# Will this change to a Trainium2 kernel pass its check?

The kernel runs 3 model parts in a row (vith, stable3, phimoe) on the 8 cores of one Trainium2 chip. It is written with Tile and Bass and kept as a source tree under src/, which a build step joins into one file. The check builds it, runs it in the instruction-level simulator with the race detector on, and compares the outputs with a reference. The source before the change passes.

## The change

~~~diff
--- a/src/common/sems.py
+++ b/src/common/sems.py
@@ -15,7 +15,7 @@
     "r_in0", "r_in1", "r_in2", "r_in3", "r_m",
     "r_n1", "r_n2", "r_h", "r_b", "r_res",
     "r_y00", "r_y01", "r_y02", "r_y10", "r_y11", "r_y20", "r_y21",
-    "t_mix", "t_h2", "t_n", "t_h", "t_y", "t_cr",
+    "t_mix", "t_h20", "t_h2", "t_n", "t_h", "t_y", "t_cr",
     "t_p0", "t_p1", "t_p2", "t_q0", "t_q1", "t_m",
     "cr0", "cr2", "hello",
 )
--- a/src/schedule.py
+++ b/src/schedule.py
@@ -7,7 +7,7 @@
 from src.vith import order as vith
 def settle(k):
     s, pool = k.s, k.pool
-    vith_sends = (s.t_mix, 2), (s.t_h2, 4), (s.t_n, 2), (s.t_p0, 2), (s.t_p1, 2), (s.t_p2, 2)
+    vith_sends = (s.t_mix, 2), (s.t_h20, 1), (s.t_h2, 3), (s.t_n, 2), (s.t_p0, 2), (s.t_p1, 2), (s.t_p2, 2)
     other_sends = (s.t_q0, 4), (s.t_q1, 4), (s.t_h, 1), (s.t_m, 1), (s.t_y, 9), (s.t_cr, 3), (s.hello, 1)
     for sem, n in vith_sends + other_sends:
         pool.wait_ge(sem, SENT * n)
--- a/src/vith/load.py
+++ b/src/vith/load.py
@@ -45,7 +45,7 @@
     for i in range(2):
         load(k, f"w_o{i}", k.t.w_o[:, i * 5 : i * 5 + 5], w[:, i * 5 : i * 5 + 5])
 def third(k):
-    k.sp.wait_ge(k.s.t_mix, 2 * SENT)
-    load(k, "w_up", k.t.w_up[:], k.ins["vith_w_up"].rearrange("(p j) n -> p j n", p=128))
-    load(k, "w_down", k.t.w_down[:], k.ins["vith_w_down"].rearrange("(p j) n -> p j n", p=128))
+    for n, sem, sent in (("w_up", k.s.t_mix, 2), ("w_down", k.s.t_h20, 1)):
+        k.sp.wait_ge(sem, sent * SENT)
+        load(k, n, getattr(k.t, n)[:], k.ins[f"vith_{n}"].rearrange("(p j) n -> p j n", p=128))
 
--- a/src/vith/mlp.py
+++ b/src/vith/mlp.py
@@ -3,12 +3,12 @@
 from src.common.stream import N
 from src.common.types import FN
 from src.vith.config import HID, KT
-from src.vith.norm2 import first_group
+from src.vith.norm2 import BY_ACT, first_group
 def hidden(k, g):
     return (k.t.hid0, k.t.hid1)[g % 2]
 def part(k, m):
     return ((k.t.part0[:], k.s.t_p0), (k.t.part1[:], k.s.t_p1), (k.t.part2[:], k.s.t_p2))[m % 3]
-def up(k, g, u, f, a, d, i=None):
+def up(k, g, u, f, a, i=None, held=None):
     s, T, pe = k.s, k.t, k.pe
     cols = slice(0, 256) if g else slice(i * 128, i * 128 + 128)
     ps = k.pa[a % 2][:, 0, cols]
@@ -18,8 +18,8 @@
         pe.wait_ge(s.ld[N["w_up"] % 16], 16 * (N["w_up"] // 16 + 1))
     pe.wait_ge(s.a_free, max(a - 1, 0))
     for j in range(KT):
-        if g == f == 0 and j in (0, 4):
-            pe.wait_ge(*((s.d_free, d) if j else (s.a_free, a)))
+        if g == f == 0 and j in (0, BY_ACT[i]):
+            pe.wait_ge((s.a_free, s.d_free)[j > 0], held[j > 0])
         tokens = T.all2[:, u, :, j].rearrange("p r i q -> p i r q") if g else first_group(k)[:, j, cols]
         op = pe.matmul(ps, T.w_up[:, j, f::HID], tokens, start=j == 0, stop=j == KT - 1)
     op.then_inc(s.a_full, 1)
--- a/src/vith/norm2.py
+++ b/src/vith/norm2.py
@@ -6,6 +6,7 @@
 from src.common.types import FN, OP
 from src.vith.config import GROUPS
 ROWS = slice(0, 96)
+BY_ACT = (4, 2)
 def part(k, n, cols, after_d):
     k.dve.wait_ge(k.s.d_free, after_d)
     return norm.part(k, n, k.t.x1[:], ROWS, 1280, range(cols.start // 320, cols.stop // 320))
@@ -40,8 +41,8 @@
 def send_first(k, n):
     s, lo = k.s, 32 * GROUPS[0]
     k.pool.wait_ge(s.n_xn, n + 1)
-    for i, recv in enumerate((s.r_h20, s.r_h20b)):
-        push(k, k.t.h2r[:, i], k.t.h2[lo + 16 * i : lo + 16 * i + 16, :], recv, s.t_h2, repeat="R p n -> S (R p) n")
+    for i, (recv, sent) in enumerate(((s.r_h20, s.t_h20), (s.r_h20b, s.t_h2))):
+        push(k, k.t.h2r[:, i], k.t.h2[lo + 16 * i : lo + 16 * i + 16, :], recv, sent, repeat="R p n -> S (R p) n")
 def send(k, after_a, after_d):
     s, T = k.s, k.t
     k.pool.wait_ge(s.a_free, after_a)
@@ -55,10 +56,10 @@
     pe.wait_ge((s.r_h20, s.r_h20b)[i], GAIN)
     out = first_group(k)[:, :, i * 128 : i * 128 + 128]
     for js, eng, free, full, n, slot in (
-        (range(4), k.act, s.a_free, s.a_full, a, k.pa[a % 2]),
-        (range(4, 10), k.dve, s.d_free, s.d_full, d, k.pd[d % 2]),
+        (range(BY_ACT[i]), k.act, s.a_free, s.a_full, a, k.pa[a % 2]),
+        (range(BY_ACT[i], 10), k.dve, s.d_free, s.d_full, d, k.pd[d % 2]),
     ):
-        place = [slot[:, x // 4, x % 4 * 128 : x % 4 * 128 + 128] for x in range(6)]
+        place = [slot[:, x // 4, x % 4 * 128 : x % 4 * 128 + 128] for x in range(8)]
         pe.wait_ge(free, max(n - 1, 0))
         for ps, j in zip(place, js):
             op = pe.matmul(ps, T.h2r[:, i, j::10], T.eye[:], start=True, stop=True)
--- a/src/vith/order.py
+++ b/src/vith/order.py
@@ -152,21 +152,24 @@
     finish.give_credit(k, g, d)
     return d
 def mlp_groups(k, a, d, y0):
-    held = []
-    for i in range(2):
-        if i:
-            a, d = norm2.first_columns(k, 1, a, d)
+    blocks, held = (a, d), []
+    for i in range(2):
         for f in range(HID):
-            a = mlp.up(k, 0, GROUPS[0], f, a, d, i)
-            if (i, f) in ((0, 2), (1, 1), (1, 3)):
-                weights.combine(k, 4 + i + f // 3)
+            a = mlp.up(k, 0, GROUPS[0], f, a, i, blocks)
+            if i == 0 and f == 2:
+                a, d = second = norm2.first_columns(k, 1, a, d)
+            if i and f in (1, 3):
+                weights.combine(k, 4 + f // 2)
+        blocks = second
         held.append(a)
     phimoe_load.middle(k, a)
     for i in range(2):
         a, d = mlp.down(k, 0, i, a, d, held[i])
         mlp.send(k, 0, i, a, d)
+        if i == 0:
+            weights.combine(k, 6)
     for f in range(HID):
-        a = mlp.up(k, 1, GROUPS[1], f, a, d)
+        a = mlp.up(k, 1, GROUPS[1], f, a)
         if f % 2 == 0:
             weights.combine(k, 7 + f // 2)
     held = a
@@ -177,7 +180,7 @@
             finish.norm_group(k, 7, 0, d)
         sends.append((i, a, d))
     for f in range(HID):
-        a = mlp.up(k, 2, GROUPS[2], f, a, d)
+        a = mlp.up(k, 2, GROUPS[2], f, a)
         if f == 0:
             d = finish.flip_group(k, 7, 0, d)
             for i, *held in sends:
~~~

## Review

The change splits the t_h2 send semaphore, delays the w_down load until t_h20, moves tile splits between act and dve in first_columns, and reorders mlp_groups. This look asks what src/vith/norm2.py does in full before the change.

~~~text
$ cat -n src/vith/norm2.py | sed -n '1,80p'
1	from src.common import norm
2	from src.common.consts import col
3	from src.common.exchange import GAIN, push
4	from src.common.flip import blocks, flip
5	from src.common.stream import N
6	from src.common.types import FN, OP
7	from src.vith.config import GROUPS
8	ROWS = slice(0, 96)
9	def part(k, n, cols, after_d):
10	    k.dve.wait_ge(k.s.d_free, after_d)
11	    return norm.part(k, n, k.t.x1[:], ROWS, 1280, range(cols.start // 320, cols.stop // 320))
12	def rows(k, n, last):
13	    norm.root(k, n, ROWS, last)
14	    norm.center(k, n, k.t.x1[:], ROWS, k.t.h2[:])
15	def add_bias(k, n):
16	    s, T, pool = k.s, k.t, k.pool
17	    pool.wait_ge(s.ld[N["b_down"] % 16], 16 * (N["b_down"] // 16 + 1))
18	    pool.wait_ge(s.n_xn, n + 1)
19	    pool.tensor_tensor(T.x1[:], T.x1[:], T.b_down[:], OP.add).then_inc(s.xo, 1)
20	def columns(k, n, a, d):
21	    s, T, pe = k.s, k.t, k.pe
22	    pe.wait_ge(s.n_xn, n + 1)
23	    halves = blocks(k.pa[a % 2], 4, 96), blocks(k.pd[d % 2], 6, 96)
24	    pe.wait_ge(s.a_free, max(a - 1, 0))
25	    flip(k, halves[0], T.h2[:], ROWS, range(4), 10).then_inc(s.a_full, 1)
26	    pe.wait_ge(s.d_free, max(d - 1, 0))
27	    flip(k, halves[1], T.h2[:], ROWS, range(4, 10), 10).then_inc(s.d_full, 1)
28	    k.act.wait_ge(s.colf, 2)
29	    k.act.wait_ge(s.a_full, a + 1)
30	    k.dve.wait_ge(s.d_full, d + 1)
31	    for j in range(10):
32	        ps = (halves[0][:, j] if j < 4 else halves[1][:, j - 4]).rearrange("p (u i q) -> p u i q", u=3, i=2)
33	        if j < 4:
34	            op = k.act.activation(T.h2T[:, :, j], ps, FN.Identity, scale=col(k, "g_m", j), bias=col(k, "b_m", j))
35	        else:
36	            op = k.dve.tensor_scalar(T.h2T[:, :, j], ps, col(k, "g_m", j), col(k, "b_m", j), OP.mult, OP.add)
37	        if j in (3, 9):
38	            op.then_inc((s.a_free, s.d_free)[j == 9], 1)
39	    return a + 1, d + 1
40	def send_first(k, n):
41	    s, lo = k.s, 32 * GROUPS[0]
42	    k.pool.wait_ge(s.n_xn, n + 1)
43	    for i, recv in enumerate((s.r_h20, s.r_h20b)):
44	        push(k, k.t.h2r[:, i], k.t.h2[lo + 16 * i : lo + 16 * i + 16, :], recv, s.t_h2, repeat="R p n -> S (R p) n")
45	def send(k, after_a, after_d):
46	    s, T = k.s, k.t
47	    k.pool.wait_ge(s.a_free, after_a)
48	    k.pool.wait_ge(s.d_free, after_d)
49	    for u, recv in zip(GROUPS[1:], (s.r_h21, s.r_h22)):
50	        push(k, T.all2[:, u], T.h2T[:, u], recv, s.t_h2, repeat="R p j i q -> S p R j i q")
51	def first_group(k):
52	    return k.t.all2[:, GROUPS[0]].rearrange("p r j i q -> p (r j i q)").rearrange("p (j n) -> p j n", j=10)
53	def first_columns(k, i, a, d):
54	    s, T, pe = k.s, k.t, k.pe
55	    pe.wait_ge((s.r_h20, s.r_h20b)[i], GAIN)
56	    out = first_group(k)[:, :, i * 128 : i * 128 + 128]
57	    for js, eng, free, full, n, slot in (
58	        (range(4), k.act, s.a_free, s.a_full, a, k.pa[a % 2]),
59	        (range(4, 10), k.dve, s.d_free, s.d_full, d, k.pd[d % 2]),
60	    ):
61	        place = [slot[:, x // 4, x % 4 * 128 : x % 4 * 128 + 128] for x in range(6)]
62	        pe.wait_ge(free, max(n - 1, 0))
63	        for ps, j in zip(place, js):
64	            op = pe.matmul(ps, T.h2r[:, i, j::10], T.eye[:], start=True, stop=True)
65	        op.then_inc(full, 1)
66	        eng.wait_ge(full, n + 1)
67	        for ps, j in zip(place, js):
68	            if eng is k.act:
69	                op = eng.activation(out[:, j], ps, FN.Identity, scale=col(k, "g_m", j), bias=col(k, "b_m", j))
70	            else:
71	                op = eng.tensor_scalar(out[:, j], ps, col(k, "g_m", j), col(k, "b_m", j), OP.mult, OP.add)
72	        op.then_inc(free, 1)
73	    return a + 1, d + 1
~~~

norm2.py shows first_columns uses up to six places of a slot, with 8 after the change, and four pushes feed t_h2 before the change, two in send_first and two in send. This look asks how src/vith/order.py orders mlp_groups.

~~~text
$ cat -n src/vith/order.py | sed -n '100,179p'
100	            a = held = value_rows((2, 5)[n], a)
101	        d = lifted = attend.lift_part(k, n, d, scored)
102	        if n < 3:
103	            d = attend.row_max(k, n + 1, 1, d, cols)
104	        else:
105	            warm.keep_d(k, d, k.t.qkT[:, 0, :512], 2)
106	        a = attend.weights(k, n, 0, a, lifted)
107	        if n:
108	            d = attend.values(k, n - 1, d, held)
109	            if n == 2:
110	                out_proj.send_mix(k, 0, d)
111	        else:
112	            a = value_rows(3, a)
113	        if n < 3:
114	            d = scored = attend.row_max(k, n + 1, 2, d, cols)
115	        for j in range(1, 3):
116	            a = attend.weights(k, n, j, a, lifted)
117	            if n == 0 and j == 1:
118	                a = value_rows(4, a)
119	        held = a
120	    warm.keep_d(k, d, k.t.qkT[:, 0, :512], 5)
121	    d = attend.values(k, 3, d, held)
122	    return a, d
123	def owner(k, a, d):
124	    out_proj.send_mix(k, 1, d)
125	    warm.keep_d(k, d, k.t.qkT[:, 0, :512], 8)
126	    weights.combine(k, 0)
127	    a, d = out_proj.flip_mix(k, a, d)
128	    warm.keep_d(k, d, k.t.qkT[:, 0, :512], 2)
129	    after = a, d
130	    for j in range(1, 4):
131	        weights.combine(k, j)
132	    for cols in (slice(0, 640), slice(640, 960), slice(960, 1280)):
133	        d = out_proj.project(k, cols, d, *after)
134	        last = norm2.part(k, 6, cols, d)
135	    phimoe_load.first(k, d)
136	    norm2.rows(k, 6, last)
137	    norm2.send_first(k, 6)
138	    a = weights.bias(k, a)
139	    a, d = norm2.columns(k, 6, a, d)
140	    norm2.send(k, a, d)
141	    norm2.add_bias(k, 6)
142	    some = k.t.raw3[:, 0, 0].rearrange("p j c -> p (j c)")[:, :512]
143	    warm.keep_d(k, d, some, 12)
144	    warm.table(k, FN.Gelu_apprx_tanh)
145	    a, d = norm2.first_columns(k, 0, a, d)
146	    k.pe.wait_ge(k.s.a_free, a - 1)
147	    for _ in range(3):
148	        k.pe.matmul(k.pa[a % 2][:, 0, :], k.t.eye[:], some, start=True, stop=True)
149	    return a, d
150	def fold(k, g, d):
151	    d = finish.fold_group(k, g, d)
152	    finish.give_credit(k, g, d)
153	    return d
154	def mlp_groups(k, a, d, y0):
155	    held = []
156	    for i in range(2):
157	        if i:
158	            a, d = norm2.first_columns(k, 1, a, d)
159	        for f in range(HID):
160	            a = mlp.up(k, 0, GROUPS[0], f, a, d, i)
161	            if (i, f) in ((0, 2), (1, 1), (1, 3)):
162	                weights.combine(k, 4 + i + f // 3)
163	        held.append(a)
164	    phimoe_load.middle(k, a)
165	    for i in range(2):
166	        a, d = mlp.down(k, 0, i, a, d, held[i])
167	        mlp.send(k, 0, i, a, d)
168	    for f in range(HID):
169	        a = mlp.up(k, 1, GROUPS[1], f, a, d)
170	        if f % 2 == 0:
171	            weights.combine(k, 7 + f // 2)
172	    held = a
173	    sends = []
174	    for i in range(2):
175	        a, d = mlp.down(k, 1, i, a, d, held, None if i else lambda d: fold(k, 0, d))
176	        if i == 0:
177	            finish.norm_group(k, 7, 0, d)
178	        sends.append((i, a, d))
179	    for f in range(HID):
~~~

The four pushes on t_h2 and the act and dve split are known. This look asks how src/vith/mlp.py orders the up and down products and their waits.

~~~text
$ cat -n src/vith/mlp.py | sed -n '1,80p'
1	from src.common.consts import col
2	from src.common.exchange import GAIN, SENT, scatter_tile
3	from src.common.stream import N
4	from src.common.types import FN
5	from src.vith.config import HID, KT
6	from src.vith.norm2 import first_group
7	def hidden(k, g):
8	    return (k.t.hid0, k.t.hid1)[g % 2]
9	def part(k, m):
10	    return ((k.t.part0[:], k.s.t_p0), (k.t.part1[:], k.s.t_p1), (k.t.part2[:], k.s.t_p2))[m % 3]
11	def up(k, g, u, f, a, d, i=None):
12	    s, T, pe = k.s, k.t, k.pe
13	    cols = slice(0, 256) if g else slice(i * 128, i * 128 + 128)
14	    ps = k.pa[a % 2][:, 0, cols]
15	    if f == 0:
16	        if g:
17	            pe.wait_ge((s.r_h21, s.r_h22)[g - 1], GAIN)
18	        pe.wait_ge(s.ld[N["w_up"] % 16], 16 * (N["w_up"] // 16 + 1))
19	    pe.wait_ge(s.a_free, max(a - 1, 0))
20	    for j in range(KT):
21	        if g == f == 0 and j in (0, 4):
22	            pe.wait_ge(*((s.d_free, d) if j else (s.a_free, a)))
23	        tokens = T.all2[:, u, :, j].rearrange("p r i q -> p i r q") if g else first_group(k)[:, j, cols]
24	        op = pe.matmul(ps, T.w_up[:, j, f::HID], tokens, start=j == 0, stop=j == KT - 1)
25	    op.then_inc(s.a_full, 1)
26	    k.act.wait_ge(s.a_full, a + 1)
27	    k.act.activation(hidden(k, g)[:, f, cols], ps, FN.Gelu_apprx_tanh, bias=col(k, "b_up", f)).then_inc(s.a_free, 1)
28	    return a + 1
29	def down(k, g, i, a, d, after_a, between=None):
30	    s, T, pe = k.s, k.t, k.pe
31	    m = 2 * g + i
32	    room, sent = part(k, m)
33	    pe.wait_ge(s.ld[N["w_down"] % 16], 16 * (N["w_down"] // 16 + 1))
34	    for c in range(2):
35	        if c and between:
36	            d = between(d)
37	        eng, free, full, n, ring = ((k.act, s.a_free, s.a_full, a, k.pa), (k.dve, s.d_free, s.d_full, d, k.pd))[c]
38	        ps = ring[n % 2]
39	        pe.wait_ge(free, max(n - 1, 0))
40	        for h in range(2):
41	            lo = c * 640 + h * 320
42	            for f in range(HID):
43	                if c == h == 0:
44	                    pe.wait_ge(s.a_free, after_a - HID + 1 + f)
45	                op = pe.matmul(ps[:, h, :320], hidden(k, g)[:, f, i * 128 : i * 128 + 128], T.w_down[:, f, lo : lo + 320], start=f == 0, stop=f == HID - 1)
46	        op.then_inc(full, 1)
47	        eng.wait_ge(full, n + 1)
48	        if m >= 3:
49	            eng.wait_ge(sent, SENT * (m // 3))
50	        out = room[:, c * 640 : c * 640 + 640].rearrange("p (h n) -> p h n", h=2)
51	        (eng.copy if eng is k.act else eng.tensor_copy)(out, ps[:, :, :320]).then_inc(free, 1)
52	    return a + 1, d + 1
53	def send(k, g, i, after_a, after_d):
54	    s = k.s
55	    room, sent = part(k, 2 * g + i)
56	    if g == 2 and i == 0:
57	        k.pool.wait_ge(s.cr0, GAIN)
58	    k.pool.wait_ge(s.a_free, after_a)
59	    k.pool.wait_ge(s.d_free, after_d)
60	    scatter_tile(k, k.t.inbox[:, 1 - g % 2, i], room, (s.r_in0, s.r_in1)[g % 2], sent)
~~~

The lines of order.py and mlp.py showed first_columns 1 between the up products of block 0 and those of block 1, which the change moves into block 0, and waits on a_free and d_free counts. Open hazards: t_h2 readers counting four sends, SP blocking on t_h20, memory that w_down may share, PSUM slots of pd, and moved combine calls. Where does src/ name these semaphores and combine?

~~~text
$ grep -rnE 't_h2\b|t_mix|weights\.combine|BY_ACT|mlp\.up|first_columns|r_h20|\bh2r\b|w_down|w_up|def combine' src
src/main.py:10:    spec |= {"vith_w_down": rows, "stable3_w_o": rows}
src/stable3/weights.py:4:def combine(k, j):
src/schedule.py:10:    vith_sends = (s.t_mix, 2), (s.t_h2, 4), (s.t_n, 2), (s.t_p0, 2), (s.t_p1, 2), (s.t_p2, 2)
src/common/sections.py:4:        "qkT P w_o w_up w_down own b_o b_down xo got mix mT h2 h2T x1 all2 h2r hid0 hid1 part0 part1 part2 inbox y0 n1 nT row3 "
src/common/sections.py:6:        "chosen_all w_gate0 w_gate1 w_gate1b w_upm cs sn qk3 v3 mix3 "
src/common/sections.py:13:        "eye low lowT sel colf eps st mv rcp y0 row3 rows4 w3 hn w_o3 pick w_gate0 w_gate1 w_gate1b w_upm cs sn P3a0 P3a1 "
src/common/sems.py:14:    "r_mix", "r_h20", "r_h20b", "r_h21", "r_h22",
src/common/sems.py:18:    "t_mix", "t_h2", "t_n", "t_h", "t_y", "t_cr",
src/vith/norm2.py:43:    for i, recv in enumerate((s.r_h20, s.r_h20b)):
src/vith/norm2.py:44:        push(k, k.t.h2r[:, i], k.t.h2[lo + 16 * i : lo + 16 * i + 16, :], recv, s.t_h2, repeat="R p n -> S (R p) n")
src/vith/norm2.py:50:        push(k, T.all2[:, u], T.h2T[:, u], recv, s.t_h2, repeat="R p j i q -> S p R j i q")
src/vith/norm2.py:53:def first_columns(k, i, a, d):
src/vith/norm2.py:55:    pe.wait_ge((s.r_h20, s.r_h20b)[i], GAIN)
src/vith/norm2.py:64:            op = pe.matmul(ps, T.h2r[:, i, j::10], T.eye[:], start=True, stop=True)
src/vith/mlp.py:18:        pe.wait_ge(s.ld[N["w_up"] % 16], 16 * (N["w_up"] // 16 + 1))
src/vith/mlp.py:24:        op = pe.matmul(ps, T.w_up[:, j, f::HID], tokens, start=j == 0, stop=j == KT - 1)
src/vith/mlp.py:33:    pe.wait_ge(s.ld[N["w_down"] % 16], 16 * (N["w_down"] // 16 + 1))
src/vith/mlp.py:45:                op = pe.matmul(ps[:, h, :320], hidden(k, g)[:, f, i * 128 : i * 128 + 128], T.w_down[:, f, lo : lo + 320], start=f == 0, stop=f == HID - 1)
src/vith/order.py:126:    weights.combine(k, 0)
src/vith/order.py:131:        weights.combine(k, j)
src/vith/order.py:145:    a, d = norm2.first_columns(k, 0, a, d)
src/vith/order.py:158:            a, d = norm2.first_columns(k, 1, a, d)
src/vith/order.py:160:            a = mlp.up(k, 0, GROUPS[0], f, a, d, i)
src/vith/order.py:162:                weights.combine(k, 4 + i + f // 3)
src/vith/order.py:169:        a = mlp.up(k, 1, GROUPS[1], f, a, d)
src/vith/order.py:171:            weights.combine(k, 7 + f // 2)
src/vith/order.py:180:        a = mlp.up(k, 2, GROUPS[2], f, a, d)
src/vith/plan.py:16:    "w_up": (139776, (128, 10, 640), BF, 0, 4),
src/vith/plan.py:17:    "w_down": (152576, (128, 5, 1280), BF, 0, 4),
src/vith/plan.py:29:    "h2r": (183936, (128, 2, 1280), BF, 2, 3),
src/vith/plan.py:43:THIRD = ["w_up", "w_down"]
src/vith/out_proj.py:16:    push(k, k.t.got[48 * u : 48 * u + 48], k.t.mix[:, 3 * u : 3 * u + 3], k.s.r_mix, k.s.t_mix, rearrange="R (S p) t c -> S (t p) R c")
src/vith/load.py:48:    k.sp.wait_ge(k.s.t_mix, 2 * SENT)
src/vith/load.py:49:    load(k, "w_up", k.t.w_up[:], k.ins["vith_w_up"].rearrange("(p j) n -> p j n", p=128))
src/vith/load.py:50:    load(k, "w_down", k.t.w_down[:], k.ins["vith_w_down"].rearrange("(p j) n -> p j n", p=128))
src/phimoe/experts.py:24:        return T.w_upm[:, x, b]
src/phimoe/order.py:18:    return k.t.w_upm[:, 0].rearrange("p b n -> p (b n)")[:, :512]
src/phimoe/plan.py:19:    "w_upm": (104448, (128, 2, 16, 448), BF, 4, 8),
src/phimoe/finish.py:11:def combine(k, i, d):
src/phimoe/load.py:39:    t, w = k.t, k.ins["phimoe_w_down"]
(41 lines in all)
~~~

Whether the down products after the first block keep valid counts is worked from mlp.py line 44. The grep showed the placement of w_up and w_down in src/vith/plan.py. This look asks which tiles lie at the bytes of w_down and over which phases.

~~~text
$ cat -n src/vith/plan.py | sed -n '1,60p'
1	from src.common.types import BF, F32
2	TENSORS = {
3	    "b_qkv": (2848, (1, 3, 160), BF, 0, 0),
4	    "row_qkv": (3808, (128, 3, 160), BF, 0, 0),
5	    "bcol_a": (4768, (128, 10, 32), BF, 0, 0),
6	    "hT": (16384, (128, 10, 768), BF, 0, 0),
7	    "xn": (31744, (128, 2, 1280), BF, 0, 0),
8	    "w_raw": (44544, (128, 3, 10, 160), BF, 0, 0),
9	    "w_qkv": (54144, (128, 3, 10, 160), BF, 0, 0),
10	    "xs": (190336, (128, 6, 1280), BF, 0, 0),
11	    "qk": (36864, (128, 6, 4, 128), BF, 0, 1),
12	    "v": (63744, (128, 6, 2, 81), BF, 0, 1),
13	    "qkT": (65696, (128, 4, 768), BF, 0, 1),
14	    "P": (16384, (128, 2, 6, 768), BF, 1, 1),
15	    "w_o": (75776, (128, 10, 1280), BF, 0, 2),
16	    "w_up": (139776, (128, 10, 640), BF, 0, 4),
17	    "w_down": (152576, (128, 5, 1280), BF, 0, 4),
18	    "own": (165376, (96, 1280), BF, 0, 2),
19	    "b_o": (205696, (96, 1280), BF, 0, 2),
20	    "b_down": (208256, (96, 1280), BF, 0, 3),
21	    "xo": (190336, (96, 1280), F32, 1, 2),
22	    "got": (167936, (96, 8, 160), BF, 1, 2),
23	    "mix": (170496, (128, 6, 160), BF, 1, 2),
24	    "mT": (172416, (128, 10, 96), BF, 2, 2),
25	    "h2": (174336, (96, 1280), BF, 2, 2),
26	    "h2T": (176896, (128, 3, 10, 2, 16), BF, 2, 4),
27	    "x1": (178816, (96, 1280), F32, 2, 6),
28	    "all2": (16384, (128, 3, 8, 10, 2, 16), BF, 2, 4),
29	    "h2r": (183936, (128, 2, 1280), BF, 2, 3),
30	    "hid0": (50944, (128, 5, 256), BF, 3, 4),
31	    "hid1": (53504, (128, 5, 256), BF, 3, 4),
32	    "part0": (56064, (128, 1280), BF, 3, 4),
33	    "part1": (58624, (128, 1280), BF, 3, 6),
34	    "part2": (61184, (128, 1280), BF, 3, 6),
35	    "inbox": (64256, (128, 2, 2, 1280), BF, 3, 6),
36	    "y0": (183936, (96, 1280), BF, 4, 8),
37	    "n1": (186496, (96, 1280), BF, 4, 5),
38	    "nT": (189056, (128, 2, 10, 32), BF, 3, 6),
39	}
40	FIRST = ["x0a", "x0b", "x1", "w_q", "w_k", "b_q", "b_k", "x2", "x3", "x4", "x5", "w_v", "b_v", "g_a", "b_a"]
41	SECOND = [f"own{t}" for t in range(6)] + ["g_m", "b_m", "b_up", "b_o", "b_down"]
42	W_O = ["w_o0", "w_o1"]
43	THIRD = ["w_up", "w_down"]
~~~

Before the change, third stands on SP with one wait on t_mix before both loads. This look asks how src/common/stream.py numbers loads onto the sixteen ld semaphores and what guards their reuse.

~~~text
$ cat -n src/common/stream.py | sed -n '1,70p'
1	from src.phimoe import plan as phimoe
2	from src.stable3 import plan as stable3
3	from src.vith import plan as vith
4	ORDER = vith.FIRST + vith.SECOND + stable3.SMALL + phimoe.EARLY + vith.W_O + stable3.EARLY + vith.THIRD
5	ORDER += phimoe.FIRST + phimoe.MIDDLE + stable3.LATE + phimoe.MIDDLE_B + phimoe.LATE_B + phimoe.LATE_A
6	N = {name: n for n, name in enumerate(ORDER)}
7	def load(k, name, dst, src, window=16, eng=None, **how):
8	    n, eng = N[name], eng or k.sp
9	    if n >= window:
10	        eng.wait_ge(k.s.ld[(n - window) % 16], 16 * ((n - window) // 16 + 1))
11	    eng.dma_start(out=dst, in_=src, **how).then_inc(k.s.ld[n % 16], 16)
~~~

The moved combine calls go to src/stable3/weights.py, whose combine starts at line 4. This look asks which engine runs it and which tiles and semaphores it waits on and raises.

~~~text
$ cat -n src/stable3/weights.py | sed -n '1,60p'
1	from src.common.consts import COLS, col
2	from src.common.stream import N
3	from src.common.types import FN, OP
4	def combine(k, j):
5	    s, T, act, dve = k.s, k.t, k.act, k.dve
6	    if j == 0:
7	        act.wait_ge(s.colf, 3)
8	        for n in ("q0", "k0", "v0"):
9	            act.wait_ge(s.ld[N[n] % 16], 16 * (N[n] // 16 + 1))
10	        for n in ("q1", "k1", "v1"):
11	            dve.wait_ge(s.ld[N[n] % 16], 16 * (N[n] // 16 + 1))
12	    act.wait_ge(s.cb_d, max(j - 1, 0))
13	    tmp = T.tmp3[:, j % 2].rearrange("p (s c) -> p s c", s=3)
14	    act.activation(tmp, T.raw3[:, :, 0, j, :], FN.Copy, scale=col(k, "g_s", j)).then_inc(s.cb_a, 1)
15	    dve.wait_ge(s.cb_a, j + 1)
16	    dve.scalar_tensor_tensor(T.w3[:, j], T.raw3[:, :, 1, j, :], col(k, "g_s", 10 + j), tmp, OP.mult, OP.add).then_inc(s.cb_d, 1)
17	def bias_columns(k):
18	    n = N["b_s"]
19	    k.dve.wait_ge(k.s.ld[n % 16], 16 * (n // 16 + 1))
20	    lo = COLS["b_s"][0]
21	    k.dve.tensor_copy(k.t.bcol[:, :, 0], k.t.cols[:, lo : lo + 20])
22	def bias(k, a):
23	    s, T, pe, act, slot = k.s, k.t, k.pe, k.act, k.pa[a % 2]
24	    pe.wait_ge(s.colf, 3)
25	    for n in ("q0", "q1", "k0", "k1", "v0", "v1"):
26	        pe.wait_ge(s.ld[N[n] % 16], 16 * (N[n] // 16 + 1))
27	    pe.wait_ge(s.a_free, max(a - 1, 0))
28	    for b in range(2):
29	        for n in range(20):
30	            rows = slice(32 * (n % 4), 32 * (n % 4) + 32)
31	            op = pe.matmul(slot[rows, b, :480], T.bcol[:, n, :], T.raw3[:, :, n // 10, n % 10, b * 160 : b * 160 + 160], start=n < 4, stop=n >= 16)
32	    op.then_inc(s.a_full, 1)
33	    act.wait_ge(s.a_full, a + 1)
34	    act.copy(T.row3[:], slot[:, :, :480]).then_inc(s.a_free, 1)
35	    return a + 1
~~~

In order.py the call phimoe_load.first stands before send_first, and middle now stands before combine 6. This look asks in src/phimoe/load.py which engine and waits these loads use.

~~~text
$ cat -n src/phimoe/load.py | sed -n '1,75p'
1	import concourse.bass as bass
2	from src.common.exchange import GAIN, SENT
3	from src.common.stream import load
4	from src.phimoe import experts
5	from src.phimoe.config import PIECES
6	from src.phimoe.plan import FIRST
7	from src.vith.load import column
8	def early(k):
9	    column(k, "g_p", k.ins["phimoe_g_m"])
10	    column(k, "b_p", k.ins["phimoe_b_m"])
11	    gates = k.ins["phimoe_gates"].rearrange("(i p) x -> p i x", p=128)
12	    load(k, "gates", k.t.gates[:], gates[:, :, bass.ds(k.pid * 2, 2)])
13	    load(k, "gates_all", k.t.gates_all[:], gates)
14	def piece(k, n, x, i, window):
15	    T, m = k.t, 16 // PIECES
16	    w = k.ins[f"phimoe_w_{n}"][x].rearrange("(p j) n -> p j n", p=128)[:, m * i : m * i + m]
17	    load(k, f"{n}{x}{i}", experts.block(k, n, x, slice(m * i, m * i + m)), w, window=window)
18	def first(k, after_d):
19	    k.sp.wait_ge(k.s.d_full, after_d)
20	    for n, name in enumerate(FIRST):
21	        if n == 1:
22	            k.sp.wait_ge(k.s.r_h22, GAIN)
23	        piece(k, "gate", int(name[4]), int(name[5]), 16 if n < 1 else 3)
24	def middle(k, after_a):
25	    k.sp.wait_ge(k.s.a_free, after_a)
26	    k.sp.wait_ge(k.s.cb_d, 10)
27	    k.sp.wait_ge(k.s.r_in0, 2 * GAIN)
28	    for i in range(PIECES - 2, PIECES):
29	        piece(k, "gate", 1, i, 3)
30	    for i in range(2):
31	        for x in range(2):
32	            piece(k, "up", x, i, 3)
33	def middle_b(k):
34	    k.sp.wait_ge(k.s.r_n1, GAIN)
35	    for i in range(2, PIECES):
36	        for x in range(2):
37	            piece(k, "up", x, i, 3)
38	def late_b(k, after_d):
39	    t, w = k.t, k.ins["phimoe_w_down"]
40	    for sem in (k.s.t_p1, k.s.t_p2, k.s.t_q1):
41	        k.sp.wait_ge(sem, 2 * SENT)
42	    k.sp.wait_ge(k.s.d_full, after_d)
43	    for j in range(3):
44	        load(k, f"dn1{j}", t.w_dn_b[:, j], w[1, j * 128 : j * 128 + 128, :], window=4)
45	def late(k, after_a):
46	    t, w = k.t, k.ins["phimoe_w_down"]
47	    k.sp.wait_ge(k.s.a_full, after_a)
48	    k.sp.wait_ge(k.s.n_xn, 10)
49	    for j in range(3):
50	        for h in range(2):
51	            cols = slice(h * 1024, h * 1024 + 1024)
52	            load(k, f"dn0{j}{h}", t.w_dn_a[:, j, cols], w[0, j * 128 : j * 128 + 128, cols], window=8)
53	    for x in range(2):
54	        load(k, f"dn{x}3", t.w_dn_a[64 * x : 64 * x + 64, 3], w[x, 384:, :], window=8)
~~~

weights.py showed combine raising cb_a and cb_d. Other readers of those counts, and of the tiles raw3, tmp3 and w3, decide whether moving combine 4, 5 and 6 is safe. Where are they, and the PSUM slots pa and pd, named, placed and read?

~~~text
$ grep -rnE 'cb_a|cb_d|raw3|tmp3|\bw3\b|hid0|hid1|\.pd\b|\.pa\b|pd =|pa =' src
src/stable3/plan.py:8:    "raw3": (101376, (128, 3, 2, 10, 320), BF, 0, 3),
src/stable3/plan.py:9:    "w3": (31744, (128, 10, 3, 320), BF, 2, 7),
src/stable3/plan.py:10:    "tmp3": (195456, (128, 2, 960), F32, 2, 3),
src/stable3/finish.py:4:    s, T, pe, act, rows, slot = k.s, k.t, k.pe, k.act, slice(32 + 32 * g, 64 + 32 * g), k.pa[a % 2]
src/stable3/weights.py:12:    act.wait_ge(s.cb_d, max(j - 1, 0))
src/stable3/weights.py:13:    tmp = T.tmp3[:, j % 2].rearrange("p (s c) -> p s c", s=3)
src/stable3/weights.py:14:    act.activation(tmp, T.raw3[:, :, 0, j, :], FN.Copy, scale=col(k, "g_s", j)).then_inc(s.cb_a, 1)
src/stable3/weights.py:15:    dve.wait_ge(s.cb_a, j + 1)
src/stable3/weights.py:16:    dve.scalar_tensor_tensor(T.w3[:, j], T.raw3[:, :, 1, j, :], col(k, "g_s", 10 + j), tmp, OP.mult, OP.add).then_inc(s.cb_d, 1)
src/stable3/weights.py:23:    s, T, pe, act, slot = k.s, k.t, k.pe, k.act, k.pa[a % 2]
src/stable3/weights.py:31:            op = pe.matmul(slot[rows, b, :480], T.bcol[:, n, :], T.raw3[:, :, n // 10, n % 10, b * 160 : b * 160 + 160], start=n < 4, stop=n >= 16)
src/stable3/out_proj.py:6:    out = blocks(k.pa[a % 2], 3, 128)
src/stable3/out_proj.py:17:    eng, free, full, ps = ((k.act, s.a_free, s.a_full, k.pa), (k.dve, s.d_free, s.d_full, k.pd))[c % 2]
src/stable3/attend.py:11:    T, ps, n = k.t, k.pd[d % 2], (i + 1) * 128
src/stable3/attend.py:20:    T, flat = k.t, blocks(k.pd[d % 2], 4, 128)
src/stable3/attend.py:23:    T, ps, n = k.t, k.pa[a % 2], (i + 1) * 128
src/stable3/attend.py:34:    sums = k.pd[d % 2][:, 0, :324].rearrange("p (h e) -> p h e", e=81)
src/stable3/load.py:14:            load(k, f"{n}{h}", t.raw3[:, i, h], I[f"stable3_w_{n}"][h * 1280 : h * 1280 + 1280, :].rearrange("(p j) n -> p j n", p=128))
src/stable3/qkv.py:28:    slot, parts = k.pa[n % 2], {"qk": (0, 1), "v": (2,)}[part]
src/stable3/qkv.py:31:        pe.wait_ge(s.cb_d, 10)
src/stable3/qkv.py:36:            pe.matmul(slot[:, u, :320], tokens, T.w3[:, j, x], start=j == 0, stop=False)
src/stable3/qkv.py:67:    out = blocks(k.pa[a % 2], 8, 128)
src/common/warm.py:5:        k.pe.matmul(k.pd[1][:, 0, :128], k.t.eye[:], k.t.eye[:], start=True, stop=True)
src/common/warm.py:9:        k.pe.matmul(k.pd[d % 2][:, 0, :], k.t.eye[:], data, start=True, stop=True)
src/common/arena.py:26:    k.pa, k.pd = ([nc.alloc_psum_tensor(f"{r}{i}", [128, 2, 512], mybir.dt.float32) for i in range(2)] for r in ("pa", "pd"))
src/common/arena.py:28:    return (k.pa[0], k.pd[0], k.pa[1], k.pd[1])[a % 4], max(a - 3, 0)
src/common/sections.py:4:        "qkT P w_o w_up w_down own b_o b_down xo got mix mT h2 h2T x1 all2 h2r hid0 hid1 part0 part1 part2 inbox y0 n1 nT row3 "
src/common/sections.py:5:        "bcol rows4 angles raw3 w3 tmp3 alln hn w_o3 gates gates_f chosen chosen_b count route pick pick_g back gates_all "
src/common/sections.py:9:        "eye low lowT sel eps st mv rcp x1 inbox y0 n1 nT row3 rows4 w3 alln hn w_o3 back cs sn P3a0 P3a1 P3b0 P3b1 part3 "
src/common/sections.py:13:        "eye low lowT sel colf eps st mv rcp y0 row3 rows4 w3 hn w_o3 pick w_gate0 w_gate1 w_gate1b w_upm cs sn P3a0 P3a1 "
src/common/sections.py:19:    return [getattr(k.t, n)[:] for n in TILES[name]] + [p[:] for p in k.pa + k.pd]
src/common/fold.py:11:    s, pe, dve, slot = k.s, k.pe, k.dve, k.pd[d % 2]
src/common/sems.py:9:    "cb_a", "cb_d",
src/vith/norm2.py:23:    halves = blocks(k.pa[a % 2], 4, 96), blocks(k.pd[d % 2], 6, 96)
src/vith/norm2.py:58:        (range(4), k.act, s.a_free, s.a_full, a, k.pa[a % 2]),
src/vith/norm2.py:59:        (range(4, 10), k.dve, s.d_free, s.d_full, d, k.pd[d % 2]),
src/vith/mlp.py:8:    return (k.t.hid0, k.t.hid1)[g % 2]
src/vith/mlp.py:14:    ps = k.pa[a % 2][:, 0, cols]
src/vith/mlp.py:37:        eng, free, full, n, ring = ((k.act, s.a_free, s.a_full, a, k.pa), (k.dve, s.d_free, s.d_full, d, k.pd))[c]
src/vith/order.py:87:        return k.pa[a % 2], max(a - 1, cols)
(63 lines in all)
~~~

The listing of src/stable3/weights.py showed that combine 0 needs loads q0, k0, v0 and the second halves. This look asks whether those names stand ahead of THIRD in the load order.

~~~text
$ grep -rnE '^(SMALL|EARLY|FIRST|MIDDLE|MIDDLE_B|LATE|LATE_A|LATE_B)\b|^(PIECES|HID|KT|GROUPS)\b|: \([0-9]+, \(' src
src/stable3/plan.py:3:    "row3": (9856, (128, 2, 480), BF, 2, 7),
src/stable3/plan.py:4:    "bcol": (11776, (128, 20, 32), BF, 0, 2),
src/stable3/plan.py:5:    "cs": (15616, (128, 4, 20), BF, 0, 7),
src/stable3/plan.py:6:    "sn": (15776, (128, 4, 20), BF, 0, 7),
src/stable3/plan.py:7:    "angles": (15936, (128, 2, 4, 10), BF, 0, 7),
src/stable3/plan.py:8:    "raw3": (101376, (128, 3, 2, 10, 320), BF, 0, 3),
src/stable3/plan.py:9:    "w3": (31744, (128, 10, 3, 320), BF, 2, 7),
src/stable3/plan.py:10:    "tmp3": (195456, (128, 2, 960), F32, 2, 3),
src/stable3/plan.py:11:    "alln": (190336, (128, 2, 8, 10, 32), BF, 4, 6),
src/stable3/plan.py:12:    "hn": (200576, (128, 10, 512), BF, 4, 7),
src/stable3/plan.py:13:    "w_o3": (16384, (128, 3, 2560), BF, 5, 7),
src/stable3/plan.py:14:    "P3a0": (162816, (128, 2, 384), BF, 5, 7),
src/stable3/plan.py:15:    "P3a1": (55040, (128, 2, 384), BF, 5, 7),
src/stable3/plan.py:16:    "P3b0": (56576, (128, 2, 512), BF, 5, 7),
src/stable3/plan.py:17:    "P3b1": (186496, (128, 2, 512), BF, 6, 7),
src/stable3/plan.py:18:    "qkT3": (133120, (128, 8, 512), BF, 5, 7),
src/stable3/plan.py:19:    "qk3": (141312, (128, 4, 8, 128), BF, 5, 7),
src/stable3/plan.py:20:    "v3": (149504, (128, 4, 4, 81), BF, 5, 7),
src/stable3/plan.py:21:    "part3": (152576, (128, 2, 2560), BF, 6, 7),
src/stable3/plan.py:22:    "y1": (178816, (96, 2560), BF, 7, 9),
src/stable3/plan.py:23:    "y1b": (20480, (96, 2560), BF, 8, 9),
src/stable3/plan.py:24:    "mix3": (4768, (128, 4, 384), BF, 4, 7),
src/stable3/plan.py:25:    "inbox3": (165376, (128, 2, 2560), BF, 5, 9),
src/stable3/plan.py:26:    "mT3": (175616, (128, 2, 3, 128), BF, 5, 7),
src/stable3/plan.py:27:    "rot": (210816, (128, 2, 8, 20), F32, 5, 7),
src/stable3/plan.py:28:    "turn": (2848, (128, 2, 8, 20), F32, 5, 7),
src/stable3/plan.py:30:SMALL = ["g_s", "b_s", "cos", "sin"]
src/stable3/plan.py:31:EARLY = ["q0", "q1", "k0", "k1", "v0", "v1"]
src/stable3/plan.py:32:LATE = ["w_o30", "w_o31", "w_o32"]
src/common/consts.py:4:    "eye": (0, (128, 128), BF, 0, 8),
src/common/consts.py:5:    "low": (256, (128, 128), BF, 0, 8),
src/common/consts.py:6:    "lowT": (512, (128, 128), BF, 0, 8),
src/common/consts.py:7:    "one_row": (768, (1, 128), BF, 0, 8),
src/common/consts.py:8:    "rows4": (13760, (128, 128), BF, 0, 8),
src/common/consts.py:9:    "sel": (1024, (128, 2, 32), BF, 0, 8),
src/common/consts.py:10:    "cols": (1152, (128, 117), BF, 0, 8),
src/common/consts.py:11:    "colf": (1408, (128, 117), F32, 0, 8),
src/common/consts.py:12:    "eps": (1888, (128, 2), F32, 0, 8),
src/common/consts.py:13:    "st": (1920, (128, 3, 4, 6), F32, 0, 8),
src/common/consts.py:14:    "mv": (2208, (128, 3, 8), F32, 0, 8),
(123 lines in all)
~~~

Whether send_first can be reached without any load behind w_down rests on the chain before it. This look asks what src/vith/out_proj.py waits on and which engines carry it.

~~~text
$ cat -n src/vith/out_proj.py | sed -n '1,60p'
1	from src.common.exchange import GAIN, push
2	from src.common.flip import blocks, flip
3	from src.common.stream import N
4	from src.common.types import OP
5	ROWS = slice(0, 96)
6	def add_bias(k):
7	    s, T, pool = k.s, k.t, k.pool
8	    for n in ("b_o", *(f"own{i}" for i in range(6))):
9	        pool.wait_ge(s.ld[N[n] % 16], 16 * (N[n] // 16 + 1))
10	    pool.wait_ge(s.n_xn, 6)
11	    pool.wait_ge(s.wsv, 1)
12	    pool.tensor_tensor(T.xo[:], T.own[:], T.b_o[:], OP.add).then_inc(s.xo, 1)
13	def send_mix(k, u, after_d):
14	    k.pool.wait_ge(k.s.hello, GAIN)
15	    k.pool.wait_ge(k.s.d_free, after_d)
16	    push(k, k.t.got[48 * u : 48 * u + 48], k.t.mix[:, 3 * u : 3 * u + 3], k.s.r_mix, k.s.t_mix, rearrange="R (S p) t c -> S (t p) R c")
17	def flip_mix(k, a, d):
18	    s, T, pe = k.s, k.t, k.pe
19	    src = T.got[:].rearrange("p r c -> p (r c)")
20	    pe.wait_ge(s.r_mix, 2 * GAIN)
21	    halves = blocks(k.pa[a % 2], 5, 96), blocks(k.pd[d % 2], 5, 96)
22	    pe.wait_ge(s.a_free, max(a - 1, 0))
23	    flip(k, halves[0], src, ROWS, range(5), 10).then_inc(s.a_full, 1)
24	    pe.wait_ge(s.d_free, max(d - 1, 0))
25	    flip(k, halves[1], src, ROWS, range(5, 10), 10).then_inc(s.d_full, 1)
26	    k.act.wait_ge(s.a_full, a + 1)
27	    k.act.copy(T.mT[:, :5], halves[0]).then_inc(s.a_free, 1)
28	    k.dve.wait_ge(s.d_full, d + 1)
29	    k.dve.tensor_copy(T.mT[:, 5:], halves[1]).then_inc(s.d_free, 1)
30	    return a + 1, d + 1
31	def project(k, cols, d, after_a, after_d):
32	    s, T, pe = k.s, k.t, k.pe
33	    ps, n = k.pd[d % 2], (cols.stop - cols.start) // 320
34	    pe.wait_ge(s.a_free, after_a)
35	    pe.wait_ge(s.d_free, max(d - 1, after_d))
36	    for w in ("w_o0", "w_o1"):
37	        pe.wait_ge(s.ld[N[w] % 16], 16 * (N[w] // 16 + 1))
38	    for u in range(n):
39	        lo = cols.start + u * 320
40	        for j in range(10):
41	            op = pe.matmul(ps[ROWS, u, :320], T.mT[:, j, :], T.w_o[:, j, lo : lo + 320], start=j == 0, stop=j == 9)
42	    op.then_inc(s.d_full, 1)
43	    k.dve.wait_ge(s.xo, 1)
44	    k.dve.wait_ge(s.d_full, d + 1)
45	    x1, xo = (x[:, cols].rearrange("p (u n) -> p u n", u=n) for x in (T.x1, T.xo))
46	    k.dve.tensor_tensor(x1, ps[ROWS, :n, :320], xo, OP.add).then_inc(s.d_free, 1)
47	    return d + 1
~~~

The chain before send_first needs its norm step: which engines in src/common/norm.py raise n_xn, and do they wait on any load behind w_down?

~~~text
$ cat -n src/common/norm.py | sed -n '1,60p'
1	from src.common.types import EPS, OP
2	def part(k, n, x, rows, width, quarters):
3	    w = width // 4
4	    for i in quarters:
5	        op = k.dve.bn_stats(k.t.st[rows, n % 3, i, :], x[:, i * w : (i + 1) * w])
6	    return op
7	def whole(k, n, x, rows):
8	    for i, cols in enumerate((slice(0, 512), slice(512, 1024), slice(1024, 1280))):
9	        op = k.dve.bn_stats(k.t.st[rows, n % 3, i, :], x[:, cols])
10	    return op
11	def root(k, n, rows, last, pieces=4):
12	    s, dve = k.s, k.dve
13	    st, mv = k.t.st[rows, n % 3, :pieces], k.t.mv[rows, n % 3]
14	    last.then_inc(s.n_st, 1)
15	    dve.wait_ge(s.n_st, n + 1)
16	    dve.bn_aggr(mv[:, 0:2], st[:]).then_inc(s.n_ag, 1)
17	    k.pool.wait_ge(s.n_ag, n + 1)
18	    mv = k.t.mv[:, n % 3]
19	    k.pool.tensor_tensor(mv[:, 3:4], mv[:, 1:2], k.t.eps[:, 0:1], OP.add).then_inc(s.n_sd, 1)
20	    k.pool.wait_ge(s.n_sd, n + 1)
21	    k.pool.tensor_tensor(mv[:, 2:3], mv[:, 3:4], k.t.eps[:, 1:2], OP.pow).then_inc(s.n_rs, 1)
22	def center(k, n, x, rows, out):
23	    mv = k.t.mv[rows, n % 3]
24	    k.dve.wait_ge(k.s.n_rs, n + 1)
25	    k.dve.tensor_scalar(out, x, mv[:, 0:1], mv[:, 2:3], OP.subtract, OP.mult).then_inc(k.s.n_xn, 1)
~~~

norm.py showed dve and pool raising the chain to n_xn with no load wait in it. The semaphore limit was not found, and order.py lines 1 to 99 were not read. Does the changed kernel pass?

## Verdict

1. The change splits t_h2, delays w_down behind t_h20, runs the second first_columns after up f 2, splits it 2 to 8, and moves combine 4 to 6.
2. Counts: the grep shows t_h2 in the name list of sems.py, in the norm2.py pushes and in settle. One plus three sends match the new settle.
3. SP cycle: send_first waits for n_xn. norm.py waits for no load; out_proj.py (w_o, b_o, own) and combine 0 (q0 to v1) wait for loads ahead of THIRD. phimoe first stands behind w_down, and send_first needs none of it. No cycle.
4. w_down at 152576 has no earlier tenant in phase 0. FIRST[2] waits for w_down through window 3 before its semaphore is reused.
5. PSUM: eight places of 128 fill the two banks of one pd; d_free n-1 guards it.
6. up for block 1 waits for a_free at j 0 and d_free at j 2, with counts from second; block 0 keeps j 4.
7. down: held[0] is now a0+6, so f waits for a0+2+f. Hidden needs a0+1, 2, 3, 5, 6 and gets a0+2 to 6: covered.
8. combine keeps its order 4, 5, 6, 7; middle still waits for cb_d 10. alln group 0 ends at 195456, where tmp3 starts.
9. Still open: the semaphore limit for one more name, likely ample. This weighs most; the kernel likely passes.

Forecast: passes.

## The check

~~~text
tile_stack_vith_stable3_phimoe.py: 45 modules, 1807 lines
Relative error of output 0 in the simulator: 3.505e-03
Relative error of output 1 in the simulator: 5.006e-03
Relative error of output 2 in the simulator: 6.035e-03
1 passed
~~~

## What the pass rests on

The check passed, with errors of 3.505e-03, 5.006e-03 and 6.035e-03, so the answer to whether the kernel passes is yes. The moved dve columns 2 and 3 of block 1 need the d_free wait at j 2 in mlp.up. Does moving that wait back to j 4 for both blocks make the kernel fail?

The d_free wait in mlp.up stands at j equal to BY_ACT[i], which is 2 for block 1. It orders the PE reads of columns 2 and 3 of all2 after dve wrote them in the second first_columns. The a_free wait at j 0 covers only columns 0 and 1. With the wait at j 4, the products at j 2 and 3 of block 1 read bytes that no wait ties to dve, since the products f 3 and f 4 of block 0 carry only a_free waits. The race detector should report a RaceCondition on all2.

~~~diff
--- a/src/vith/mlp.py
+++ b/src/vith/mlp.py
@@ -18,7 +18,7 @@
         pe.wait_ge(s.ld[N["w_up"] % 16], 16 * (N["w_up"] // 16 + 1))
     pe.wait_ge(s.a_free, max(a - 1, 0))
     for j in range(KT):
-        if g == f == 0 and j in (0, BY_ACT[i]):
+        if g == f == 0 and j in (0, 4):
             pe.wait_ge((s.a_free, s.d_free)[j > 0], held[j > 0])
         tokens = T.all2[:, u, :, j].rearrange("p r i q -> p i r q") if g else first_group(k)[:, j, cols]
         op = pe.matmul(ps, T.w_up[:, j, f::HID], tokens, start=j == 0, stop=j == KT - 1)
~~~

The build should succeed and the run should stop with a RaceCondition between a dve write in first_columns and a PE matmul read in mlp.up, likely on all2 columns 2 or 3 of block 1.

~~~text
tile_stack_vith_stable3_phimoe.py: 45 modules, 1807 lines
E   concourse.bass_interp.WorkerRaceCondition: Worker process crashed during simulation: 1 (exit code 1), 2 (exit code 1), 3 (exit code 1), 4 (exit code 1), 5 (exit code 1), 6 (exit code 1), 7 (exit code 1), 8 (exit code 1)
E   Worker 1 raised bass_rust.RaceCondition: Single-core race (core 0)
E   READ(timed_kernel/all2_134) without proper synchronization with prior op WRITE(timed_kernel/all2_134) which is DVE instruction #119, but this READ is only synchronized with DVE instructions through #118.
E   Prior Instruction I-1554 : DVE TensorScalarPtr wait:S[d_full]>=27 out=[dt.bfloat16@timed_kernel/all2_134_set+3200:[[7680, 128], [1, 128]]] in=[dt.float32@pd0_set:[[1024, 128], [1, 128]], dt.float32@timed_kernel/colf_101_set+22:[[117, 128], [1, 1]], dt.float32@timed_kernel/colf_101_set+32:[[117, 128], [1, 1]]] op0=AluOpType.mult reverse0=False op1=AluOpType.add reverse1=False apply_transpose=False is_tensor_scalar_addr=False is_scalar_tensor_tensor=False is_tensor_tensor_scan=False negate_second_output=False  layer=timed_kernel
E   Current Instruction I-1593 :  PE Matmult out=[dt.float32@pa0_set+128:[[1024, 128], [1, 128]]] in=[dt.bfloat16@timed_kernel/all2_134_set+3200:[[7680, 128], [1, 128]], dt.bfloat16@timed_kernel/w_up_122_set+1280:[[6400, 128], [5, 128]]] start_tensor_calc=False stop_tensor_calc=False tile_size=(128, 128) tile_position=(0, 0)  layer=timed_kernel
E   Prior WRITE AP: PhysicalAccessPattern(ap=[[7680, 128], [1, 128]], offset=3200, dtype=dt.bfloat16, dynamic_ap_info=None, memref='timed_kernel/all2_134', memsetref='timed_kernel/all2_134_set', shape_register=None, bass_ap=None)
E   Current READ AP: PhysicalAccessPattern(ap=[[7680, 128], [1, 128]], offset=3200, dtype=dt.bfloat16, dynamic_ap_info=None, memref='timed_kernel/all2_134', memsetref='timed_kernel/all2_134_set', shape_register=None, bass_ap=None)
E   Shadow view of prior WRITE:222
E   Shadow view of current READ:222
E   Prior Instruction Traceback:
E     File "test_sim_stack_vith_stable3_phimoe.py", line 1161, in test_tile_stack_vith_stable3_phimoe
E       _rtest()
E     File "test_sim_stack_vith_stable3_phimoe.py", line 867, in test_tile_stack_vith_stable3_phimoe
E       _ret = tile_stack_vith_stable3_phimoe_kernel(tc, ins, outs)
E     File "src/main.py:13, in tile_stack_vith_stable3_phimoe_kernel
E       schedule__run(common_kernel__open_kernel(tc, ins, outs))
E     File "src/schedule.py:31, in schedule__run
E       a, d = vith_order__mlp_groups(k, a, d, y0[1])
E     File "src/vith/order.py:160, in vith_order__mlp_groups
E       a, d = second = vith_norm2__first_columns(k, 1, a, d)
E     File "src/vith/norm2.py:72, in vith_norm2__first_columns
E       op = eng.tensor_scalar(out[:, j], ps, common_consts__col(k, "g_m", j), common_consts__col(k, "b_m", j), common_types__OP.mult, common_types__OP.add)
E   Current Instruction Traceback:
E     File "test_sim_stack_vith_stable3_phimoe.py", line 1161, in test_tile_stack_vith_stable3_phimoe
E       _rtest()
E     File "test_sim_stack_vith_stable3_phimoe.py", line 867, in test_tile_stack_vith_stable3_phimoe
E       _ret = tile_stack_vith_stable3_phimoe_kernel(tc, ins, outs)
E     File "src/main.py:13, in tile_stack_vith_stable3_phimoe_kernel
E       schedule__run(common_kernel__open_kernel(tc, ins, outs))
E     File "src/schedule.py:31, in schedule__run
E       a, d = vith_order__mlp_groups(k, a, d, y0[1])
E     File "src/vith/order.py:158, in vith_order__mlp_groups
E       a = vith_mlp__up(k, 0, vith_config__GROUPS[0], f, a, i, blocks)
E     File "src/vith/mlp.py:24, in vith_mlp__up
E       op = pe.matmul(ps, T.w_up[:, j, f::vith_config__HID], tokens, start=j == 0, stop=j == vith_config__KT - 1)
E   caused by RuntimeError: in instruction I-1593: OpDebugInfo(OpDebugInfoData { op_name: None, tensorizer_id: None, filename: Some("tile_stack_vith_stable3_phimoe.py"), lineno: Some(1269), bass_funcname: Some("vith_mlp__up"), kernel_name: Some("test_tile_stack_vith_stable3_phimoe:timed_kernel"), 
E   (The other workers' errors are in this exception's `raised`, and on stderr.)
1 failed
~~~

## Why

In the second first_columns of src/vith/norm2.py, dve now writes columns 2 to 9 of block 1 in all2, where act used to write columns 2 and 3. In src/vith/mlp.py the first up call (f 0) of each block of group 0 makes PE wait for d_free at j equal to BY_ACT[i], so at j 2 in block 1. The changed kernel passed. With that wait at j 4, a RaceCondition named the dve write in first_columns and the PE Matmult read in up, both at all2 offset 3200, column 2 of block 1. The runs do not isolate the t_h20 split, the later w_down load or the moved combine calls.

The kernel passed with the d_free wait at the first column that dve writes, and raced when dve wrote from column 2 and the wait stood at column 4.

Read before the verdict: src/vith/norm2.py:1-80, src/vith/order.py:100-179, src/vith/mlp.py:1-80, src/vith/plan.py:1-60, src/common/stream.py:1-70, src/stable3/weights.py:1-60, src/phimoe/load.py:1-75, src/vith/out_proj.py:1-60, src/common/norm.py:1-60.
